# Will this change to a Trainium2 kernel pass its check?

The kernel runs 3 model parts in a row (dcn, ernie, nllbd) on the 8 cores of one Trainium2 chip. It is written with Tile and Bass and kept as a source tree under src/, which a build step joins into one file. The check builds it, runs it in the instruction-level simulator with the race detector on, and compares the outputs with a reference. The source before the change passes.

## The change

~~~diff
--- a/src/common/kit.py
+++ b/src/common/kit.py
@@ -16,6 +16,8 @@
         self.arena = Arena(sbuf, psum, slots, stages, SBUF_LIMIT)
         self.model.bank_of = self.arena.bank_of
         self.flags: set[str] = set()
+        self.chain = None
+        self.left: dict[str, float] = {}
         self.stream, self.pipeline = Stream(self, loads), Pipeline(self)
         self.sb, self.ring = self.arena.sb, self.arena.ring
         self.exchanges: dict[str, float] = {}
@@ -34,6 +36,7 @@
         self.log.append((stage, self.model.now))
         self.stream.pump()
     def stage(self, name: str, groups):
+        self.chain.left = self.left.get(name, self.chain.left)
         self.enter(name)
         yield from groups
         self.flags.add(name)
--- a/src/common/mm.py
+++ b/src/common/mm.py
@@ -1,6 +1,5 @@
 from src.common.dims import F32, P
 from src.common.model import FAST, LEAST, PE, Emptied
-from src.common.weave import DUMMY
 WARM_BANK = 5
 def busy(count: int, columns: int) -> float:
     return count * max(LEAST, columns * FAST)
@@ -24,7 +23,7 @@
     pairs = [(ones[:1, :tokens], row) for row in rows] + [(lhsT(k), weight(k)) for k in range(k_tiles)]
     return accumulate(nc, ps, pairs)
 def warm(kit, count: int = 1) -> None:
-    some, n = kit.sb("warm"), DUMMY
+    some, n = kit.sb("warm"), 256
     ps = kit.arena.bank(WARM_BANK, (P, n), F32, "ps_warm")
     accumulate(kit.nc, ps[:], [(some[:, :P], some[:])] * count)
 
--- a/src/common/weave.py
+++ b/src/common/weave.py
@@ -1,9 +1,7 @@
-from src.common.model import BAR, FAST, PE, is_ap
+from src.common.model import is_ap
 AFTER = "after"
 PATIENCE = 0.3
 SAME = 0.12
-DUMMY = 256
-SPARE = 1.08
 def straight(groups):
     while True:
         try:
@@ -13,6 +11,7 @@
 class Chain:
     def __init__(self, name: str, groups):
         self.name, self.groups, self.done, self.group = name, groups, False, None
+        self.left = 0.0
     def trace(self) -> None:
         self.group = next(self.groups, None)
         self.done = self.group is None
@@ -21,24 +20,27 @@
         if engine == AFTER:
             return 0.0 if rest[0] in flags else float("inf")
         return max([model.free[engine]] + [model.when_written(x) if is_ap(x) else x.when_free(model) for x in rest[1:]])
-def weave(model, chains: list[Chain], flags: set, warm, between) -> None:
+def weave(kit, chains: list[Chain]) -> None:
+    model = kit.model
+    def trace(chain: Chain) -> None:
+        kit.chain = chain
+        chain.trace()
+        kit.net.send_deferred()
     for chain in chains:
-        chain.trace()
+        trace(chain)
     while any(not c.done for c in chains):
-        waiting = [(c.start(model, flags), rank, c) for rank, c in enumerate(chains) if not c.done]
-        start, rank, chain = min(waiting, key=lambda w: w[:2])
-        assert start < float("inf"), [(c.name, c.group) for _, _, c in waiting]
+        waiting = sorted(((c.start(model, kit.flags), -c.left, i) for i, c in enumerate(chains) if not c.done))
+        start, left, i = waiting[0]
+        chain = chains[i]
+        assert start < float("inf"), [(c.name, c.group) for c in chains]
         engine, *rest = chain.group
         if engine != AFTER:
-            for other_start, other_rank, other in waiting:
-                patience = min(PATIENCE, rest[0]) if other.group[0] == engine else SAME
-                if other_rank < rank and other_start < start + patience:
-                    start, rank, chain = other_start, other_rank, other
+            rivals = [w for w in waiting if w[1] < left and chains[w[2]].group[0] != AFTER]
+            for other_start, _, j in sorted(rivals, key=lambda w: w[1]):
+                patience = min(PATIENCE, rest[0]) if chains[j].group[0] == engine else SAME
+                if other_start < start + patience:
+                    start, chain = other_start, chains[j]
                     break
             model.now = start
-        if chain.group[0] == PE:
-            while model.free[PE] + DUMMY * FAST + 0.05 < start and model.work(start) < SPARE * BAR:
-                warm()
-        chain.trace()
-        between()
+        trace(chain)
 
--- a/src/plan.py
+++ b/src/plan.py
@@ -6,21 +6,21 @@
 from src.nllbd import plan as nllbd
 LONG = [
     ("dcn.in", 0, 8), ("dcn.c0", 8, 13), ("dcn.d1", 12, 22), ("dcn.d2", 21, 36), ("dcn.c1", 25, 36),
-    ("dcn.d3", 35, 40), ("dcn.c2", 39, 52), ("ernie.norm", 51, 63), ("nllbd.mem", 60, 65), ("ernie.qkv.a", 62, 73),
-    ("ernie.attn.a", 70, 77), ("ernie.o.a", 74, 79), ("ernie.x1.a", 76, 88), ("ernie.up.a", 85, 98),
-    ("ernie.down.a", 95, 101), ("ernie.out.a", 98, 107), ("nllbd.in", 104, 117), ("nllbd.qkv", 114, 119),
-    ("nllbd.attn", 116, 122), ("nllbd.o", 119, 133), ("nllbd.cq", 130, 137), ("nllbd.cattn", 134, 142),
-    ("nllbd.co", 139, 153), ("nllbd.up", 150, 158), ("nllbd.down", 155, 161), ("nllbd.out", 158, 198),
-    ("end", 197, 198),
+    ("dcn.d3", 35, 40), ("dcn.c2", 39, 52), ("ernie.norm", 51, 63), ("nllbd.mem", 60, 66), ("ernie.qkv.a", 63, 75),
+    ("ernie.attn.a", 72, 79), ("ernie.o.a", 76, 82), ("ernie.x1.a", 79, 94), ("ernie.up.a", 91, 117),
+    ("ernie.down.a", 114, 123), ("ernie.out.a", 120, 131), ("nllbd.in", 128, 150), ("nllbd.qkv", 147, 152),
+    ("nllbd.attn", 149, 156), ("nllbd.o", 153, 179), ("nllbd.cq", 176, 187), ("nllbd.cattn", 184, 192),
+    ("nllbd.co", 189, 202), ("nllbd.up", 199, 208), ("nllbd.down", 205, 211), ("nllbd.out", 208, 214),
+    ("end", 214, 214),
 ]
 HEAVY = [
-    ("ernie.attn.e", 77, 89), ("ernie.attn.b", 86, 107), ("ernie.attn.c", 104, 128), ("ernie.x1.b", 125, 148),
-    ("ernie.x1.c", 145, 175), ("ernie.out.b", 172, 189), ("ernie.out.c", 186, 200), ("end.fill", 197, 198),
+    ("ernie.attn.e", 74, 88), ("ernie.attn.b", 85, 104), ("ernie.attn.c", 101, 123), ("ernie.x1.b", 120, 146),
+    ("ernie.x1.c", 143, 175), ("ernie.out.b", 172, 197), ("ernie.out.c", 194, 217), ("end.fill", 214, 214),
 ]
 LIGHT = [
-    ("nllbd.ckv", 62, 77), ("ernie.qkv.e", 74, 80), ("ernie.qkv.b", 77, 89), ("ernie.qkv.c", 86, 107),
-    ("ernie.o.b", 104, 128), ("ernie.o.c", 125, 148), ("ernie.up.b", 145, 169), ("ernie.down.b", 166, 175),
-    ("ernie.up.c", 172, 183), ("ernie.down.c", 180, 198),
+    ("nllbd.ckv", 83, 84), ("ernie.qkv.e", 63, 77), ("ernie.qkv.b", 74, 97), ("ernie.qkv.c", 94, 104),
+    ("ernie.o.b", 101, 119), ("ernie.o.c", 116, 146), ("ernie.up.b", 143, 169), ("ernie.down.b", 166, 175),
+    ("ernie.up.c", 172, 185), ("ernie.down.c", 182, 214),
 ]
 STAGES = [Stage(*s, chain) for chain, stages in enumerate((LONG, HEAVY, LIGHT)) for s in stages]
 FIRST, LAST = "dcn.in", "end"
@@ -40,7 +40,7 @@
         *held("ernie.hT.all.a", e["out"], n["vectors"][1:2], e["up"], e["down"]),
         *held("ernie.osum.in.a", n["narrow"][:2]),
         *held("ernie.h2T.all.a", n["narrow"][2:], n["own"]),
-        *held("nllbd.in", n["cross"], n["mlp"][:1]),
-        *held("nllbd.mix.own", n["mlp"][1:]),
+        *held("nllbd.in", n["cross"]),
+        *held("nllbd.mix.own", n["mlp"]),
     ]
 
--- a/src/schedule.py
+++ b/src/schedule.py
@@ -18,8 +18,16 @@
 from src.nllbd import mlp as nllbd_mlp
 OUTPUTS = {"out0": (4, SHARE), "out1.a": (1, SHARE // 2), "out1.e": (1, SHARE // 2), "out1.b": (1, SHARE), "out1.c": (1, SHARE)}
 EXCHANGES = {
-    "ernie.hT.all.a": (8.0, 12.0), "ernie.osum.in.a": (5.5, 5.0), "ernie.h2T.all.a": (5.0, 8.0), "ernie.part.in.a": (5.0, 3.5),
-    "nllbd.in": (4.0, 14.0), "nllbd.mix.own": (4.0, 16.0), "nllbd.mix.cross": (4.0, 14.0), "nllbd.part.in": (4.0, 2.0),
+    "ernie.hT.all.a": (8.5, 12.0), "ernie.osum.in.a": (6.0, 5.0), "ernie.h2T.all.a": (6.0, 8.0), "ernie.part.in.a": (6.0, 3.5),
+    "nllbd.in": (4.5, 14.0), "nllbd.mix.own": (4.5, 16.0), "nllbd.mix.cross": (4.5, 14.0), "nllbd.part.in": (4.0, 2.0),
+}
+LEFT = {
+    "ernie.norm": 200, "nllbd.mem": 90, "ernie.qkv.a": 100, "ernie.attn.a": 99, "ernie.o.a": 98, "ernie.x1.a": 78, "ernie.up.a": 70,
+    "ernie.out.a": 60, "nllbd.in": 56, "nllbd.qkv": 48, "nllbd.attn": 46, "nllbd.o": 38, "nllbd.cq": 33, "nllbd.cattn": 30,
+    "nllbd.co": 22, "nllbd.up": 18, "nllbd.down": 14, "nllbd.out": 7,
+    "ernie.attn.e": 95, "ernie.attn.b": 94, "ernie.attn.c": 85, "ernie.x1.b": 75, "ernie.x1.c": 60, "ernie.out.b": 20, "ernie.out.c": 14,
+    "nllbd.ckv": 40, "ernie.qkv.e": 96, "ernie.qkv.b": 97, "ernie.qkv.c": 90, "ernie.o.b": 84, "ernie.o.c": 72, "ernie.up.b": 54,
+    "ernie.down.b": 44, "ernie.up.c": 38, "ernie.down.c": 30,
 }
 def run(tc, ins, outs) -> None:
     with tc.sbuf_pool(name="sbuf", bufs=1) as sbuf, tc.psum_pool(name="psum", bufs=1) as psum, tc.manual_schedule():
@@ -30,8 +38,8 @@
         with exchange.opened(kit, landings) as kit.net:
             dcn(kit)
             kit.exchanges, kit.outputs = EXCHANGES, make_outputs(kit)
-            chains = [Chain("long", long_chain(kit)), Chain("heavy", heavy_chain(kit)), Chain("light", light_chain(kit))]
-            weave(kit.model, chains, kit.flags, lambda: warm(kit), kit.net.send_deferred)
+            kit.left = LEFT
+            weave(kit, [Chain("long", long_chain(kit)), Chain("heavy", heavy_chain(kit)), Chain("light", light_chain(kit))])
             kit.enter("end.fill")
             kit.outputs["out1.c"].send()
             kit.outputs["out1.c"].own()
@@ -82,7 +90,6 @@
     tail.finish(kit, sums)
 def long_chain(kit):
     high, stage, landed = kit.ring(6, 2), kit.stage, kit.net.landed
-    wide = kit.ring(6, 2, more=(3, 4))
     y0, y1a = kit.outputs["out0"], kit.outputs["out1.a"]
     kit.hooks = {
         "ernie.osum.in.a": [lambda: ernie_enter.gather(kit, 2)],
@@ -95,8 +102,8 @@
     yield PE, 0.2
     kit.vec.turn("nllbd.turned", kit.ring(7, 1))
     yield from stage("nllbd.mem", memory.turned(kit, kit.ring(0, 2)))
-    yield from stage("ernie.qkv.a", qkv.run(kit, wide, QUERIES["a"]))
-    yield from stage("ernie.attn.a", attention.attend(kit, "a", (0,), kit.ring(3, 2), kit.ring(6, 1), kit.ring(7, 1)))
+    yield from stage("ernie.qkv.a", qkv.run(kit, high, QUERIES["a"]))
+    yield from stage("ernie.attn.a", attention.attend(kit, "a", (0,), high, high, high))
     yield from stage("ernie.o.a", oproj.run(kit, high, A))
     yield from stage("ernie.x1.a", oproj.norm(kit, high, A))
     yield PE, 0.2
@@ -150,14 +157,14 @@
         kit.outputs[name].finish()
     yield from stage("ernie.out.c", ernie_leave.run(kit, low, C))
 def light_chain(kit):
-    ring, stage, landed = kit.ring(3, 2), kit.stage, kit.net.landed
+    ring, stage, landed = kit.ring(3, 3), kit.stage, kit.net.landed
     yield AFTER, "nllbd.mem"
-    yield from stage("nllbd.ckv", memory.products(kit, kit.ring(0, 2)))
-    yield AFTER, "ernie.attn.a"
     yield from stage("ernie.qkv.e", qkv.run(kit, ring, QUERIES["e"]))
     for name in "bc":
         yield from landed(f"ernie.hT.all.{name}")
         yield from stage(f"ernie.qkv.{name}", qkv.run(kit, ring, QUERIES[name]))
+        if name == "b":
+            yield from stage("nllbd.ckv", memory.products(kit, ring))
     for c in (B, C):
         yield AFTER, f"ernie.attn.{c.name}"
         yield from stage(f"ernie.o.{c.name}", oproj.run(kit, ring, c))
~~~

## Review

The diff moves the stage numbers in src/plan.py, replaces PSUM rings in src/schedule.py and re-orders the weave. Stage numbers name when tiles are live, so the first question is what src/plan.py turns them into and what else it passes along.

~~~text
$ cat -n src/plan.py | sed -n '1,60p'
1	from dataclasses import replace
2	from src.common import consts
3	from src.common.arena import Stage
4	from src.dcn import plan as dcn
5	from src.ernie import plan as ernie
6	from src.nllbd import plan as nllbd
7	LONG = [
8	    ("dcn.in", 0, 8), ("dcn.c0", 8, 13), ("dcn.d1", 12, 22), ("dcn.d2", 21, 36), ("dcn.c1", 25, 36),
9	    ("dcn.d3", 35, 40), ("dcn.c2", 39, 52), ("ernie.norm", 51, 63), ("nllbd.mem", 60, 65), ("ernie.qkv.a", 62, 73),
10	    ("ernie.attn.a", 70, 77), ("ernie.o.a", 74, 79), ("ernie.x1.a", 76, 88), ("ernie.up.a", 85, 98),
11	    ("ernie.down.a", 95, 101), ("ernie.out.a", 98, 107), ("nllbd.in", 104, 117), ("nllbd.qkv", 114, 119),
12	    ("nllbd.attn", 116, 122), ("nllbd.o", 119, 133), ("nllbd.cq", 130, 137), ("nllbd.cattn", 134, 142),
13	    ("nllbd.co", 139, 153), ("nllbd.up", 150, 158), ("nllbd.down", 155, 161), ("nllbd.out", 158, 198),
14	    ("end", 197, 198),
15	]
16	HEAVY = [
17	    ("ernie.attn.e", 77, 89), ("ernie.attn.b", 86, 107), ("ernie.attn.c", 104, 128), ("ernie.x1.b", 125, 148),
18	    ("ernie.x1.c", 145, 175), ("ernie.out.b", 172, 189), ("ernie.out.c", 186, 200), ("end.fill", 197, 198),
19	]
20	LIGHT = [
21	    ("nllbd.ckv", 62, 77), ("ernie.qkv.e", 74, 80), ("ernie.qkv.b", 77, 89), ("ernie.qkv.c", 86, 107),
22	    ("ernie.o.b", 104, 128), ("ernie.o.c", 125, 148), ("ernie.up.b", 145, 169), ("ernie.down.b", 166, 175),
23	    ("ernie.up.c", 172, 183), ("ernie.down.c", 180, 198),
24	]
25	STAGES = [Stage(*s, chain) for chain, stages in enumerate((LONG, HEAVY, LIGHT)) for s in stages]
26	FIRST, LAST = "dcn.in", "end"
27	GROUPS = [*dcn.GROUPS, *ernie.GROUPS, *nllbd.GROUPS]
28	LANDING = "dcn.in"
29	LANDINGS = [s.name for s in (*dcn.landings(LANDING), *ernie.landings(LANDING), *nllbd.landings(LANDING))]
30	def slots():
31	    shared = [*consts.slots(FIRST, LAST, "ernie.qkv.c", "ernie.norm"), *(slot for group in GROUPS for slot in group.slots())]
32	    return shared + dcn.slots() + dcn.landings(LANDING) + ernie.slots() + ernie.landings(LANDING) + nllbd.slots() + nllbd.landings(LANDING)
33	def loads():
34	    d, e, n = dcn.loads(), ernie.loads(), nllbd.loads()
35	    held = lambda event, *groups: [replace(load, after=event) for group in groups for load in group]
36	    return [
37	        *d["c0"], *d["cols"],
38	        *held("dcn.x", d["d1"][:1]), *d["d1"][1:], *d["d2"][:1], *d["c1"], *d["d2"][1:], *d["d3"], *d["rows"][:1], *d["c2"], *d["rows"][1:],
39	        *e["cols"], *e["rope"], *n["vectors"][:1], *n["vectors"][2:], *e["heads"], *n["memory"],
40	        *held("ernie.hT.all.a", e["out"], n["vectors"][1:2], e["up"], e["down"]),
41	        *held("ernie.osum.in.a", n["narrow"][:2]),
42	        *held("ernie.h2T.all.a", n["narrow"][2:], n["own"]),
43	        *held("nllbd.in", n["cross"], n["mlp"][:1]),
44	        *held("nllbd.mix.own", n["mlp"][1:]),
45	    ]
~~~

Lines 25 to 45 show that each tuple becomes a Stage with a chain index; they do not show how lifetimes follow. The new plan puts nllbd.ckv at 83 to 84, inside ernie.qkv.b at 74 to 97. How does the imported Stage in src/common/arena.py decide overlap, placement and waits?

~~~text
$ cat -n src/common/arena.py | sed -n '1,80p'
1	from dataclasses import dataclass
2	from src.common.dims import BANK, BANKS, P, size_of
3	ALIGN = 32
4	MARGINS = ((16.0, 20.0), (12.0, 15.0), (8.0, 15.0), (5.0, 12.0), (1.0, 10.0))
5	@dataclass(frozen=True)
6	class Stage:
7	    name: str
8	    start: float
9	    end: float
10	    chain: int = 0
11	@dataclass(frozen=True)
12	class Slot:
13	    name: str
14	    shape: tuple
15	    dtype: object
16	    born: str
17	    dies: str
18	    copies: int = 1
19	    @property
20	    def stride(self) -> int:
21	        n = size_of(self.dtype)
22	        for d in self.shape[1:]:
23	            n *= d
24	        return -(-n // ALIGN) * ALIGN
25	    @property
26	    def nbytes(self) -> int:
27	        return self.stride * self.copies
28	def place(slots: list[Slot], stages: list[Stage], margins=MARGINS[-1]) -> tuple[dict[str, int], int]:
29	    near, far = margins
30	    at = {s.name: (i, s) for i, s in enumerate(stages)}
31	    life = {}
32	    for s in slots:
33	        (a, born), (b, dies) = at[s.born], at[s.dies]
34	        assert s.name not in life and born.start <= dies.end, s.name
35	        life[s.name] = (a, born, b, dies)
36	    def before(x, y) -> bool:
37	        (_, _, end, dies), (start, born, _, _) = x, y
38	        if dies.chain == born.chain:
39	            return end < start and dies.end + near <= born.start
40	        return dies.end + far <= born.start
41	    def apart(x, y) -> bool:
42	        return before(x, y) or before(y, x)
43	    done: list[tuple[int, int, tuple]] = []
44	    offsets = {}
45	    for slot in sorted(slots, key=lambda s: (-s.nbytes, life[s.name][0], life[s.name][2])):
46	        mine = life[slot.name]
47	        busy = sorted((lo, hi) for lo, hi, other in done if not apart(mine, other))
48	        start = 0
49	        for lo, hi in busy:
50	            if start + slot.nbytes <= lo:
51	                break
52	            start = max(start, hi)
53	        offsets[slot.name] = start
54	        done.append((start, start + slot.nbytes, mine))
55	    return offsets, max(hi for _, hi, _ in done)
56	class Ring:
57	    def __init__(self, arena: "Arena", first: int, count: int, more: tuple = ()):
58	        assert first + count <= BANKS
59	        self.arena, self.banks, self.count, self.turn = arena, [*range(first, first + count), *more], count + len(more), 0
60	    def next(self, shape, dtype, name: str = "ps"):
61	        nbytes = size_of(dtype)
62	        for d in shape[1:]:
63	            nbytes *= d
64	        wide = -(-nbytes // BANK)
65	        if self.turn % self.count + wide > self.count:
66	            self.turn = 0
67	        bank = self.banks[self.turn % self.count]
68	        self.turn = (self.turn + wide) % self.count
69	        return self.arena.bank(bank, shape, dtype, name)
70	class Arena:
71	    def __init__(self, sbuf, psum, slots: list[Slot], stages: list[Stage], limit: int):
72	        self.sbuf, self.psum = sbuf, psum
73	        self.slots = {s.name: s for s in slots}
74	        for margins in MARGINS:
75	            self.offsets, self.total = place(slots, stages, margins)
76	            if self.total <= limit:
77	                break
78	        assert self.total <= limit, f"the plan takes {self.total} bytes of a partition, {limit} are there"
79	        self.tiles: dict[tuple[str, int], object] = {}
80	        self.bank_of: dict[str, int] = {}
~~~

Lines 36 to 40 of src/common/arena.py show reuse permitted by planned stage numbers, with an index condition within a chain; no run-time event is checked there. Rings at lines 60 to 69 rotate blindly. What do lines 80 onward do when a tile or bank is taken over by another, and which waits or releases result?

~~~text
$ cat -n src/common/arena.py | sed -n '80,130p'
80	        self.bank_of: dict[str, int] = {}
81	    def sb(self, name: str, copy: int = 0):
82	        slot = self.slots[name]
83	        copy %= slot.copies
84	        if (name, copy) not in self.tiles:
85	            offset = self.offsets[name] + copy * slot.stride
86	            tile = self.sbuf.tile(list(slot.shape), slot.dtype, offset=offset, name=f"{name.replace('.', '_')}_{copy}")
87	            self.tiles[name, copy] = tile
88	        return self.tiles[name, copy]
89	    def bank(self, bank: int, shape, dtype, name: str):
90	        assert shape[0] <= P
91	        tile = self.psum.tile(list(shape), dtype, offset=bank * BANK, name=name)
92	        self.bank_of[tile[:].tensor.name] = bank
93	        return tile
94	    def ring(self, first: int, count: int, more: tuple = ()) -> Ring:
95	        return Ring(self, first, count, more)
~~~

The diff hunk at long_chain hands one two-bank ring, high, to attention three times, and light takes banks 3 to 5. Which banks does the long chain of src/schedule.py use, and in what order do its first stages stand?

~~~text
$ cat -n src/schedule.py | sed -n '24,103p'
24	def run(tc, ins, outs) -> None:
25	    with tc.sbuf_pool(name="sbuf", bufs=1) as sbuf, tc.psum_pool(name="psum", bufs=1) as psum, tc.manual_schedule():
26	        kit = Kit(tc, ins, outs, sbuf, psum, plan.STAGES, plan.slots(), plan.loads())
27	        kit.vec = Vectors(kit, plan.GROUPS)
28	        landings = {name: kit.sb(name)[:] for name in plan.LANDINGS}
29	        landings |= {name: outputs.landing(kit, name, *sizes) for name, sizes in OUTPUTS.items()}
30	        with exchange.opened(kit, landings) as kit.net:
31	            dcn(kit)
32	            kit.exchanges, kit.outputs = EXCHANGES, make_outputs(kit)
33	            chains = [Chain("long", long_chain(kit)), Chain("heavy", heavy_chain(kit)), Chain("light", light_chain(kit))]
34	            weave(kit.model, chains, kit.flags, lambda: warm(kit), kit.net.send_deferred)
35	            kit.enter("end.fill")
36	            kit.outputs["out1.c"].send()
37	            kit.outputs["out1.c"].own()
38	            nllbd_leave.finish(kit)
39	            kit.outputs["out1.c"].finish(fence=True)
40	        kit.enter("end")
41	        print("LOG", kit.model.free[PE], [(n, round(t, 1)) for n, t in kit.log])
42	def make_outputs(kit) -> dict:
43	    y0, ya, yb, yc = (kit.sb(name) for name in ("dcn.y", "ernie.y.a", "ernie.y.b", "ernie.y.c"))
44	    half, out = SHARE // 2, lambda name, *args, **more: outputs.Output(kit, name, *args, **more)
45	    every = [
46	        out("out0", y0[:], 0, 0, blocks=4, pieces=4),
47	        out("out1.a", ya[:], 1, 0, part=(1, 2)),
48	        out("out1.e", yb[:half, :], 1, 0, part=(0, 2)),
49	        out("out1.b", yb[half:, :], 1, 1),
50	        out("out1.c", yc[:], 1, 2),
51	    ]
52	    return {o.name: o for o in every}
53	def dcn(kit) -> None:
54	    consts.make(kit)
55	    dcn_enter.load(kit)
56	    kit.enter("dcn.in")
57	    warm(kit, 38)
58	    turns = kit.ring(2, 4)
59	    dcn_enter.turned(kit, turns, 0)
60	    kit.enter("dcn.c0")
61	    tiles = cross.start(kit, kit.ring(0, 2))
62	    dcn_enter.turned(kit, turns, 1)
63	    dcn_enter.own_channels(kit)
64	    kit.vec.turn("dcn.cols", kit.ring(6, 1))
65	    cross.run(kit, 0, tiles)
66	    kit.enter("dcn.d1")
67	    deep.first(kit, kit.ring(2, 4))
68	    kit.enter("dcn.d2")
69	    sums = deep.start_second(kit, kit.ring(2, 2))
70	    kit.enter("dcn.c1")
71	    cross.run(kit, 1, pairs.banks(kit.ring(0, 2), 4))
72	    deep.second(kit, sums)
73	    kit.enter("dcn.d3")
74	    sums = deep.last(kit, kit.ring(4, 4))
75	    kit.enter("dcn.c2")
76	    tail.cross(kit, kit.ring(0, 4))
77	    tail.norm(kit)
78	    rope.double(kit)
79	    warm(kit, 22)
80	    kit.vec.turn("ernie.cols", kit.ring(3, 1))
81	    kit.model.reset()
82	    tail.finish(kit, sums)
83	def long_chain(kit):
84	    high, stage, landed = kit.ring(6, 2), kit.stage, kit.net.landed
85	    wide = kit.ring(6, 2, more=(3, 4))
86	    y0, y1a = kit.outputs["out0"], kit.outputs["out1.a"]
87	    kit.hooks = {
88	        "ernie.osum.in.a": [lambda: ernie_enter.gather(kit, 2)],
89	        "ernie.h2T.all.a": [lambda: y0.send(1)],
90	        "nllbd.in": [lambda: y0.send(1)],
91	        "nllbd.mix.own": [lambda: y0.send(2), lambda: y1a.send(1)],
92	    }
93	    yield from stage("ernie.norm", ernie_enter.run(kit, kit.ring(0, 4)))
94	    yield from rope.tables(kit, kit.ring(2, 2))
95	    yield PE, 0.2
96	    kit.vec.turn("nllbd.turned", kit.ring(7, 1))
97	    yield from stage("nllbd.mem", memory.turned(kit, kit.ring(0, 2)))
98	    yield from stage("ernie.qkv.a", qkv.run(kit, wide, QUERIES["a"]))
99	    yield from stage("ernie.attn.a", attention.attend(kit, "a", (0,), kit.ring(3, 2), kit.ring(6, 1), kit.ring(7, 1)))
100	    yield from stage("ernie.o.a", oproj.run(kit, high, A))
101	    yield from stage("ernie.x1.a", oproj.norm(kit, high, A))
102	    yield PE, 0.2
103	    kit.vec.turn("nllbd.norms", high)
~~~

Line 84 gives high banks 6 and 7; the old line 99 gave three roles banks 3 and 4, 6, and 7. Arena lines 81 to 93 place tiles by offset and issue no wait themselves. The diff hunks reach heavy and light chains: which banks and AFTER waits do they name?

~~~text
$ cat -n src/schedule.py | sed -n '103,182p'
103	    kit.vec.turn("nllbd.norms", high)
104	    yield from stage("ernie.up.a", mlp.up(kit, high, A))
105	    yield from stage("ernie.down.a", mlp.down(kit, high, A))
106	    y0.own()
107	    yield from stage("ernie.out.a", ernie_leave.run(kit, high, A))
108	    yield from stage("nllbd.in", nllbd_enter.send(kit))
109	    yield from nllbd_enter.begin(kit)
110	    yield from narrow.norm(kit, high, kit.sb("nllbd.in"), "a", parts=2)
111	    yield from stage("nllbd.qkv", narrow.qkv(kit, high))
112	    yield from stage("nllbd.attn", attend.own(kit, high))
113	    banks = yield from residual.begin(kit, high, "o")
114	    yield from stage("nllbd.o", residual.run(kit, banks, "o", kit.sb("nllbd.in")))
115	    yield from stage("nllbd.cq", narrow.norm(kit, high, kit.sb("nllbd.x"), "c"))
116	    yield from narrow.cross_q(kit, high)
117	    yield AFTER, "nllbd.ckv"
118	    yield from stage("nllbd.cattn", attend.cross(kit, high))
119	    banks = yield from residual.begin(kit, high, "co")
120	    yield from stage("nllbd.co", residual.run(kit, banks, "co", kit.sb("nllbd.x")))
121	    yield from stage("nllbd.up", narrow.norm(kit, high, kit.sb("nllbd.x"), "m"))
122	    yield from nllbd_mlp.up(kit, high)
123	    yield from stage("nllbd.down", nllbd_mlp.down(kit, high))
124	    y0.finish()
125	    y1a.own()
126	    y1a.finish()
127	    ps = yield from nllbd_leave.begin(kit, high)
128	    yield from stage("nllbd.out", nllbd_leave.run(kit, ps))
129	    kit.long_done = True
130	def heavy_chain(kit):
131	    low, stage, landed = kit.ring(0, 3), kit.stage, kit.net.landed
132	    rings = kit.ring(0, 2), kit.ring(2, 1), kit.ring(2, 1)
133	    yield AFTER, "ernie.qkv.e"
134	    yield from stage("ernie.attn.e", attention.attend(kit, "e", (1,), *rings))
135	    yield AFTER, "ernie.qkv.b"
136	    yield from stage("ernie.attn.b", attention.attend(kit, "b", (2, 3), *rings))
137	    yield AFTER, "ernie.qkv.c"
138	    yield from stage("ernie.attn.c", attention.attend(kit, "c", (4, 5), *rings))
139	    for c in (B, C):
140	        yield from landed(f"ernie.osum.in.{c.name}")
141	        yield from stage(f"ernie.x1.{c.name}", oproj.norm(kit, low, c))
142	    yield from landed("ernie.part.in.b")
143	    yield from stage("ernie.out.b", ernie_leave.run(kit, low, B))
144	    for name in ("out1.e", "out1.b"):
145	        yield POOL, 0.1
146	        kit.outputs[name].send()
147	        kit.outputs[name].own()
148	    yield from landed("ernie.part.in.c")
149	    for name in ("out1.e", "out1.b"):
150	        kit.outputs[name].finish()
151	    yield from stage("ernie.out.c", ernie_leave.run(kit, low, C))
152	def light_chain(kit):
153	    ring, stage, landed = kit.ring(3, 2), kit.stage, kit.net.landed
154	    yield AFTER, "nllbd.mem"
155	    yield from stage("nllbd.ckv", memory.products(kit, kit.ring(0, 2)))
156	    yield AFTER, "ernie.attn.a"
157	    yield from stage("ernie.qkv.e", qkv.run(kit, ring, QUERIES["e"]))
158	    for name in "bc":
159	        yield from landed(f"ernie.hT.all.{name}")
160	        yield from stage(f"ernie.qkv.{name}", qkv.run(kit, ring, QUERIES[name]))
161	    for c in (B, C):
162	        yield AFTER, f"ernie.attn.{c.name}"
163	        yield from stage(f"ernie.o.{c.name}", oproj.run(kit, ring, c))
164	    for c in (B, C):
165	        yield from landed(f"ernie.h2T.all.{c.name}")
166	        yield from stage(f"ernie.up.{c.name}", mlp.up(kit, ring, c))
167	        yield from stage(f"ernie.down.{c.name}", mlp.down(kit, ring, c))
~~~

Plan line 32 joins ernie.slots() into the slots to be placed, line 34 takes ernie.loads() for the loads, and arena lines 36 to 40 rely on the born and dies names. Which ernie slots are born or die at a stage whose number or order the diff moved?

~~~text
$ cat -n src/ernie/plan.py | sed -n '1,80p'
1	from src.common.arena import Slot
2	from src.common.dims import BF16, CORES, D, F32, HALF, KD, P, SHARE
3	from src.common.stream import blocks
4	from src.common.vectors import Group
5	from src.ernie import rope
6	from src.ernie.config import A, BLOCKS, C, CHUNKS, HEADS, HIDDEN, MINE, PARTS, QUERIES, TOKENS
7	GROUPS = [Group("ernie.cols", {"ernie_g_a": D, "ernie_g_m": D}, "dcn.in", "dcn.c2", "ernie.x1.c")]
8	KH = HIDDEN // P
9	WIDE = SHARE * CORES
10	def query_slots(q) -> list[Slot]:
11	    at = lambda name: f"ernie.{name}.{q.name}"
12	    n = WIDE if q.keys else CORES * q.share
13	    return [
14	        Slot(at("raw"), (P, n), BF16, at("qkv"), at("qkv"), copies=3),
15	        Slot(at("rope"), (P, n), BF16, at("qkv"), at("qkv"), copies=4),
16	        *([Slot(at("vT"), (P, n), BF16, at("qkv"), at("qkv"))] if q.keys else []),
17	    ]
18	def attention_slots(name: str, keys: int) -> list[Slot]:
19	    at = lambda part: f"ernie.{part}.{name}"
20	    return [
21	        Slot(at("p"), (P, 1, keys * P), BF16, at("attn"), at("attn"), copies=3),
22	        Slot(at("pT"), (P, keys, HEADS, P), BF16, at("attn"), at("attn"), copies=2),
23	        Slot(at("sm"), (P, 3, 1), F32, at("attn"), at("attn"), copies=4),
24	    ]
25	def chunk_slots(c) -> list[Slot]:
26	    at = lambda name: f"ernie.{name}.{c.name}"
27	    first_mix = {"a": "ernie.attn.a", "b": "ernie.attn.e", "c": "ernie.attn.c"}[c.name]
28	    return [
29	        Slot(at("mix"), (P, HEADS, CORES, c.share), BF16, first_mix, at("o")),
30	        Slot(at("osum"), (P, CORES, KD, c.share), BF16, at("o"), at("x1")),
31	        Slot(at("x1T"), (P, KD, c.share), F32, at("x1"), at("out")),
32	        Slot(at("x1g"), (P, KD, c.share), F32, at("x1"), at("x1")),
33	        Slot(at("sq"), (P, KD, c.share), BF16, at("x1"), at("x1")),
34	        Slot(at("ms"), (c.share, 1), F32, at("x1"), at("x1")),
35	        Slot(at("diag"), (c.share, c.share), F32, at("x1"), at("x1")),
36	        Slot(at("h2T"), (P, KD, c.share), BF16, at("x1"), at("up")),
37	        Slot(at("th"), (P, c.tokens), F32, at("up"), at("up"), copies=2),
38	        Slot(at("act"), (P, c.tokens), F32, at("up"), at("up"), copies=2),
39	        Slot(at("hidT"), (P, KH, c.tokens), BF16, at("up"), at("down")),
40	        Slot(at("part"), (P, CORES, KD, c.share), BF16, at("down"), at("out")),
41	        Slot(at("yT"), (P, KD, c.share), BF16, at("out"), at("out")),
42	        Slot(at("y"), (c.share, D), BF16, at("out"), "end" if c is A else "end.fill"),
43	    ]
44	def landings(born: str) -> list[Slot]:
45	    out = [Slot(f"ernie.hT.all.{name}", (P, CORES, KD, SHARE), BF16, born, f"ernie.qkv.{last}") for name, last in zip("abc", "ebc")]
46	    for c in CHUNKS:
47	        at = lambda name: f"ernie.{name}.{c.name}"
48	        out += [
49	            Slot(at("osum.in"), (P, CORES, KD, c.share), BF16, born, at("x1")),
50	            Slot(at("h2T.all"), (P, CORES, KD, c.share), BF16, born, at("up")),
51	            Slot(at("part.in"), (P, CORES, KD, c.share), BF16, born, at("out")),
52	        ]
53	    return out
54	def slots() -> list[Slot]:
55	    qkv, attn = "ernie.qkv.c", "ernie.attn.c"
56	    out = [slot for q in QUERIES.values() for slot in query_slots(q)] + [slot for c in CHUNKS for slot in chunk_slots(c)]
57	    out += [slot for name, keys in (("a", 2), ("e", 2), ("b", 4), ("c", BLOCKS)) for slot in attention_slots(name, keys)]
58	    return out + [
59	        *(Slot(f"ernie.hT.{name}", (P, KD, SHARE), BF16, "ernie.norm", "ernie.attn.a") for name in "abc"[:PARTS]),
60	        Slot("ernie.wq", (P, KD, HEADS * P), BF16, "dcn.in", qkv),
61	        Slot("ernie.wk", (P, KD, P), BF16, "dcn.in", qkv),
62	        Slot("ernie.wv", (P, KD, P), BF16, "dcn.in", qkv),
63	        Slot("ernie.wo", (P, HEADS, D), BF16, "dcn.c2", f"ernie.o.{C.name}"),
64	        Slot("ernie.wg", (P, KD, HIDDEN), BF16, "ernie.norm", f"ernie.up.{C.name}"),
65	        Slot("ernie.wu", (P, KD, HIDDEN), BF16, "ernie.norm", f"ernie.up.{C.name}"),
66	        Slot("ernie.wd", (P, KH, D), BF16, "dcn.c2", f"ernie.down.{C.name}"),
67	        Slot("ernie.cs", (P, 2, BLOCKS, 64), BF16, "dcn.in", "ernie.norm"),
68	        Slot("ernie.cs2", (P, 2, BLOCKS, 64, 2), BF16, "dcn.c2", "ernie.norm"),
69	        Slot("ernie.cosT", (P, TOKENS), BF16, "ernie.norm", qkv),
70	        Slot("ernie.sinT", (P, TOKENS), BF16, "ernie.norm", qkv),
71	        Slot("ernie.y0T", (P, KD, MINE), BF16, "ernie.norm", f"ernie.x1.{C.name}"),
72	        Slot("ernie.y0g", (P, KD, MINE), F32, "ernie.norm", "ernie.norm"),
73	        Slot("ernie.junk", (P, HALF), BF16, "dcn.c2", "dcn.c2", copies=2),
74	        Slot("ernie.ss", (P, 2), F32, "dcn.c2", "ernie.norm"),
75	        Slot("ernie.diag", (P, MINE), F32, "ernie.norm", "ernie.norm"),
76	        Slot("ernie.qT", (P, HEADS, TOKENS), BF16, "ernie.qkv.a", attn),
77	        Slot("ernie.kT", (P, TOKENS), BF16, "ernie.qkv.a", attn),
78	        Slot("ernie.v", (P, BLOCKS, P), BF16, "ernie.qkv.a", attn),
79	    ]
80	def loads():
~~~

The diff moves nllbd.ckv behind ernie.qkv.b, and src/plan.py line 32 also joins nllbd.slots(). Which nllbd slots name nllbd.mem, nllbd.ckv or later stages as birth or death, and which landings live beside them?

~~~text
$ cat -n src/nllbd/plan.py | sed -n '1,80p'
1	from src.common.arena import Slot
2	from src.common.dims import BF16, CORES, D, F32, KD, P
3	from src.common.stream import blocks, whole
4	from src.common.vectors import Group
5	from src.nllbd.config import HEADS, HIDDEN, MEM_BLOCKS, MEMORY, TOKENS
6	GROUPS = [
7	    Group("nllbd.turned", {f"nllbd_b_{n}": P for n in ("q", "k", "cq", "ck")}, "dcn.in", "ernie.norm", "nllbd.cq"),
8	    Group("nllbd.norms", {**{f"nllbd_{v}_{n}": D for n in "acm" for v in "gb"}, "nllbd_b_up": HIDDEN}, "ernie.qkv.a", "ernie.up.a", "nllbd.up"),
9	    Group("nllbd.rows", {"nllbd_b_cv": P, "nllbd_b_v": P, "nllbd_b_o": D, "nllbd_b_co": D, "nllbd_b_down": P}, "dcn.in", "", "nllbd.down"),
10	]
11	KH = HIDDEN // P
12	def slots() -> list[Slot]:
13	    narrow = {"wq": "qkv", "wk": "qkv", "wv": "qkv", "wcq": "cq", "wck": "ckv", "wcv": "ckv"}
14	    return [Slot(f"nllbd.{n}", (P, KD, P), BF16, "ernie.o.a" if last != "ckv" else "dcn.c2", f"nllbd.{last}") for n, last in narrow.items()] + [
15	        Slot("nllbd.wo", (P, KD, D), BF16, "ernie.up.a", "nllbd.o"),
16	        Slot("nllbd.wco", (P, KD, D), BF16, "nllbd.attn", "nllbd.co"),
17	        Slot("nllbd.wup", (P, KD, HIDDEN), BF16, "nllbd.in", "nllbd.up"),
18	        Slot("nllbd.wd", (P, KH, D), BF16, "nllbd.in", "nllbd.down"),
19	        Slot("nllbd.mem", (P, MEM_BLOCKS, D), BF16, "dcn.c2", "nllbd.mem"),
20	        Slot("nllbd.memT", (P, KD, MEMORY), BF16, "nllbd.mem", "nllbd.ckv"),
21	        Slot("nllbd.ckT", (P, MEMORY), BF16, "nllbd.ckv", "nllbd.cattn"),
22	        Slot("nllbd.cv", (P, MEM_BLOCKS, P), BF16, "nllbd.ckv", "nllbd.cattn"),
23	        Slot("nllbd.x", (TOKENS, D), F32, "nllbd.o", "nllbd.out"),
24	        Slot("nllbd.stat", (TOKENS, 4, 6), F32, "nllbd.in", "nllbd.up"),
25	        Slot("nllbd.mv", (TOKENS, 2), F32, "nllbd.in", "nllbd.up"),
26	        Slot("nllbd.rstd", (TOKENS, 1), F32, "nllbd.in", "nllbd.up"),
27	        Slot("nllbd.h", (TOKENS, D), BF16, "nllbd.in", "nllbd.up"),
28	        Slot("nllbd.hT", (P, KD, TOKENS), BF16, "nllbd.in", "nllbd.up"),
29	        Slot("nllbd.qT", (P, TOKENS), BF16, "nllbd.qkv", "nllbd.cattn"),
30	        Slot("nllbd.kT", (P, TOKENS), BF16, "nllbd.qkv", "nllbd.attn"),
31	        Slot("nllbd.v", (TOKENS, P), BF16, "nllbd.qkv", "nllbd.attn"),
32	        Slot("nllbd.p", (TOKENS, HEADS, MEMORY), BF16, "nllbd.attn", "nllbd.cattn"),
33	        Slot("nllbd.pT", (P, HEADS, MEM_BLOCKS, TOKENS), BF16, "nllbd.attn", "nllbd.cattn"),
34	        Slot("nllbd.sm", (TOKENS, 3, HEADS), F32, "nllbd.attn", "nllbd.cattn"),
35	        Slot("nllbd.mix", (P, TOKENS), BF16, "nllbd.attn", "nllbd.cattn"),
36	        Slot("nllbd.hidT", (P, KH, TOKENS), BF16, "nllbd.up", "nllbd.down"),
37	        Slot("nllbd.part", (TOKENS, D), BF16, "nllbd.down", "nllbd.out"),
38	        Slot("nllbd.last", (TOKENS, P), BF16, "nllbd.out", "end"),
39	    ]
40	def landings(born: str) -> list[Slot]:
41	    return [
42	        Slot("nllbd.in", (P, D), BF16, born, "nllbd.o"),
43	        Slot("nllbd.mix.own", (P, CORES, TOKENS), BF16, born, "nllbd.o"),
44	        Slot("nllbd.mix.cross", (P, CORES, TOKENS), BF16, born, "nllbd.co"),
45	        Slot("nllbd.part.in", (TOKENS, CORES, P), BF16, born, "nllbd.out"),
46	        Slot("nllbd.last.all", (TOKENS, CORES, P), BF16, born, "end"),
47	    ]
48	def loads():
49	    narrow = lambda n: blocks(f"nllbd.w{n}", f"nllbd_w_{n}", KD, 0, P)
50	    mem = lambda kit: kit.ins["nllbd_mem"].rearrange("(b p) d -> p b d", p=P)
51	    memory = [narrow("ck"), narrow("cv"), whole("nllbd.mem", mem)]
52	    return {
53	        "vectors": [g.load() for g in GROUPS],
54	        "memory": memory,
55	        "narrow": [narrow(n) for n in ("q", "k", "v", "cq")],
56	        "own": [blocks("nllbd.wo", "nllbd_w_o", KD, 0, D)],
57	        "cross": [blocks("nllbd.wco", "nllbd_w_co", KD, 0, D)],
58	        "mlp": [blocks("nllbd.wup", "nllbd_w_up", KD, 0, HIDDEN), blocks("nllbd.wd", "nllbd_w_down", KH, 0, D)],
59	    }
~~~

The nllbd slots show memT, wck and wcv dying at nllbd.ckv, 84. The light lines show ernie.qkv.e formerly waited on ernie.attn.a; now on nllbd.mem. hT.a to c die at ernie.attn.a, ernie line 59. Who uses ernie.hT.all.a, who sends hT, and where are sends deferred?

~~~text
$ grep -rnE 'landed|hT\.|deferred|warm\(|kit\.left|kit\.chain|long_done|DUMMY|SPARE|def enter|def open|def send|weave|\.when_free|ps_free|exchanges' src
src/ernie/shares.py:28:    landed = kit.sb(f"ernie.{name}.in.{c.name}")
src/ernie/shares.py:30:    yield from in_units(kit.nc, ps, ps[:], [(kit.sb("ident")[:], landed[:, r, :, :]) for r in range(CORES)], KD * c.share)
src/ernie/plan.py:45:    out = [Slot(f"ernie.hT.all.{name}", (P, CORES, KD, SHARE), BF16, born, f"ernie.qkv.{last}") for name, last in zip("abc", "ebc")]
src/ernie/plan.py:59:        *(Slot(f"ernie.hT.{name}", (P, KD, SHARE), BF16, "ernie.norm", "ernie.attn.a") for name in "abc"[:PARTS]),
src/ernie/enter.py:36:        nc.vector.tensor_tensor(out=kit.sb(f"ernie.hT.{'abc'[part]}")[:], in0=gained[:, :, cols], in1=over, op=ALU.mult)
src/ernie/enter.py:38:            yield POOL, 0.1, kit.sb("ernie.hT.a")[:]
src/ernie/enter.py:43:    kit.net.gather(f"ernie.hT.all.{name}", kit.sb(f"ernie.hT.{name}")[:], "R p k t -> S p R k t", fill=part > 0)
src/ernie/qkv.py:7:    nc, wq, v, every = kit.nc, kit.sb("ernie.wq"), kit.sb("ernie.v"), kit.sb(f"ernie.hT.all.{'abc'[q.part]}")
src/nllbd/enter.py:4:def send(kit):
src/schedule.py:8:from src.common.weave import AFTER, Chain, weave
src/schedule.py:21:    "ernie.hT.all.a": (8.0, 12.0), "ernie.osum.in.a": (5.5, 5.0), "ernie.h2T.all.a": (5.0, 8.0), "ernie.part.in.a": (5.0, 3.5),
src/schedule.py:32:            kit.exchanges, kit.outputs = EXCHANGES, make_outputs(kit)
src/schedule.py:34:            weave(kit.model, chains, kit.flags, lambda: warm(kit), kit.net.send_deferred)
src/schedule.py:57:    warm(kit, 38)
src/schedule.py:79:    warm(kit, 22)
src/schedule.py:84:    high, stage, landed = kit.ring(6, 2), kit.stage, kit.net.landed
src/schedule.py:129:    kit.long_done = True
src/schedule.py:131:    low, stage, landed = kit.ring(0, 3), kit.stage, kit.net.landed
src/schedule.py:140:        yield from landed(f"ernie.osum.in.{c.name}")
src/schedule.py:142:    yield from landed("ernie.part.in.b")
src/schedule.py:148:    yield from landed("ernie.part.in.c")
src/schedule.py:153:    ring, stage, landed = kit.ring(3, 2), kit.stage, kit.net.landed
src/schedule.py:159:        yield from landed(f"ernie.hT.all.{name}")
src/schedule.py:165:        yield from landed(f"ernie.h2T.all.{c.name}")
src/dcn/tail.py:5:from src.common.weave import straight
src/common/mm.py:3:from src.common.weave import DUMMY
src/common/mm.py:26:def warm(kit, count: int = 1) -> None:
src/common/mm.py:27:    some, n = kit.sb("warm"), DUMMY
src/common/kit.py:21:        self.exchanges: dict[str, float] = {}
src/common/kit.py:28:        self.long_done = False
src/common/kit.py:31:    def enter(self, stage: str) -> None:
src/common/outputs.py:13:    def send(self, count: int = 99) -> None:
src/common/weave.py:5:DUMMY = 256
src/common/weave.py:6:SPARE = 1.08
src/common/weave.py:23:        return max([model.free[engine]] + [model.when_written(x) if is_ap(x) else x.when_free(model) for x in rest[1:]])
src/common/weave.py:24:def weave(model, chains: list[Chain], flags: set, warm, between) -> None:
src/common/weave.py:40:            while model.free[PE] + DUMMY * FAST + 0.05 < start and model.work(start) < SPARE * BAR:
src/common/weave.py:41:                warm()
src/common/exchange.py:7:from src.common.weave import AFTER
src/common/exchange.py:26:        self.deferred: list = []
(51 lines in all)
~~~

src/ernie/qkv.py line 7 reads hT.all, and enter.py line 43 hands hT to kit.net.gather with fill for later parts. exchange.py line 26 holds a deferred list. PSUM turnover, the memT lifetime, reuse of the hT source and the trigger order are open. What do gather, landed and send_deferred issue, and do they wait by count when ernie.qkv.e runs early?

~~~text
$ cat -n src/common/exchange.py | sed -n '14,93p'
14	    return PhysicalAddress.from_phys(logical_to_physical_core_id(logical, arm.node_id_4), node_id=arm.node_id_4)
15	def target(arm, rank: int) -> dict:
16	    pa = address(arm, rank)
17	    return {"pid": pa.pnc, "routing_id": pa.rid, "dma_engine_mask": get_dma_mask_from_physical(arm.pa.phys, pa.phys)}
18	def incoming(arm, rank: int) -> int:
19	    return get_dma_mask_from_physical(address(arm, rank).phys, arm.pa.phys).bit_count()
20	class Exchange:
21	    def __init__(self, kit, cc, landings: dict):
22	        self.kit, self.cc, self.landings = kit, cc, landings
23	        self.sem = dict(zip(landings, cc.sems, strict=True))
24	        self.rings_free = 0.0
25	        self.next_send = float("inf")
26	        self.deferred: list = []
27	    def _touch(self, name: str):
28	        some = self.landings[name]
29	        while len(some.shape) > 2:
30	            some = some[:, 0]
31	        return self.kit.nc.gpsimd.tensor_copy(out=self.kit.sb("fence")[:1, :1], in_=some[:1, :1])
32	    def send_deferred(self) -> None:
33	        while self.deferred and (self.kit.long_done or self.kit.model.now < self.next_send - AHEAD):
34	            name, src, form = self.deferred.pop(0)
35	            self._send(name, src, form)
36	    def _send(self, name: str, src, form: dict) -> None:
37	        model, out, sem = self.kit.model, self.landings[name], self.sem[name]
38	        inc = self.cc.remote_dma_broadcast_einops(out, src, remote_sem=sem, **form)
39	        self.cc.wait_inc(sem, inc, acquire=[out])
40	        start = max(model.free[POOL], model.when_written(src))
41	        model.free[POOL] = start + 0.05
42	        nbytes = out.nbytes() / RATE
43	        if name in self.kit.exchanges:
44	            took, until = self.kit.exchanges[name]
45	            arrival = start + took + 0.5 * max(0.0, self.rings_free - start)
46	            self.next_send = arrival + until
47	        else:
48	            arrival = max(start, self.rings_free) + nbytes + FIXED
49	        self.rings_free = max(start, self.rings_free) + nbytes
50	        model.arrives(out, arrival)
51	        self.kit.flags.add(f"{name}.sent")
52	    def _broadcast(self, name: str, src, fill: bool, **form) -> None:
53	        if fill:
54	            self.deferred.append((name, src, form))
55	            self.send_deferred()
56	            return
57	        self._send(name, src, form)
58	        if name in self.kit.exchanges:
59	            self.kit.event(name, self._touch(name))
60	            for send in self.kit.hooks.get(name, []):
61	                send()
62	    def gather(self, name: str, src, pattern: str, sizes=None, fill: bool = False) -> None:
63	        self._broadcast(name, src, fill, repeat=pattern, sizes=sizes)
64	    def scatter(self, name: str, src, pattern: str, sizes=None, fill: bool = False) -> None:
65	        self._broadcast(name, src, fill, rearrange=pattern, sizes=sizes)
66	    def landed(self, name: str):
67	        if f"{name}.sent" not in self.kit.flags:
68	            yield AFTER, f"{name}.sent"
69	    def swap_pairs(self, name: str, pieces: list) -> None:
70	        out, sem = self.landings[name], self.sem[name]
71	        for arm in self.kit.tc.SwitchCoreId([ARM]):
72	            for piece, src in pieces:
73	                self.cc.remote_dma(piece(out), src, remote_sem=sem, **target(arm, arm.logical % CORES ^ 1))
74	        self.cc.wait_inc(sem, ALL_ENGINES * len(pieces), acquire=[out])
75	    def to_first(self, name: str, piece, src) -> None:
76	        sem = self.sem[name]
77	        for arm in self.kit.tc.SwitchCoreId([ARM]):
78	            rank = arm.logical % CORES
79	            if rank:
80	                self.cc.remote_dma(piece(rank), src, remote_sem=sem, **target(arm, 0))
81	        self.rings_free = max(self.kit.model.now, self.rings_free) + (CORES - 1) * src.nbytes() / RATE
82	    def end_first(self, name: str, pieces: int) -> None:
83	        out, sem = self.landings[name], self.sem[name]
84	        for arm in self.kit.tc.SwitchCoreId([ARM]):
85	            if arm.logical % CORES == 0:
86	                self.cc.wait_inc(sem, pieces * sum(incoming(arm, r) for r in range(1, CORES)), acquire=[out])
87	@contextmanager
88	def opened(kit, landings: dict):
89	    with kit.tc.collective(replica_groups=GROUPS, shared_outs=list(landings.values()), sems=len(landings)) as cc:
90	        yield Exchange(kit, cc, landings)
~~~

The shared ring of the new ernie.attn.a is open; that call passes high three times where the old one used four distinct banks in three roles. How does the attend function of src/ernie/attention.py, named in the diff as attention.attend, allocate and hold its PSUM tiles across yields?

~~~text
$ cat -n src/ernie/attention.py | sed -n '1,75p'
1	from src.common.dims import BF16, F32, HALF, P, spans
2	from src.common.mm import busy, turn
3	from src.common.model import DVE, PE, SCALAR, Emptied
4	from src.common.softmax import divide, peak, powers
5	from src.ernie.config import HEADS, home, keys_of
6	ONE = slice(0, 1)
7	def scores(kit, ps, head: int, block: int) -> None:
8	    nc, width, masks, kT = kit.nc, keys_of(block) * P, kit.sb("masks"), kit.sb("ernie.kT")
9	    q = kit.sb("ernie.qT")[:, head, block * P : (block + 1) * P]
10	    mask = (masks[:, 0::2, :], masks[:, 1:3, :])[block] if block < 2 else masks[:, 0, :]
11	    masked = slice(width - (2 * P if block < 2 else P), width)
12	    nc.tensor.matmul(ps[:, masked], lhsT=kit.sb("ident")[:], rhs=mask, start=True, stop=False)
13	    nc.tensor.matmul(ps[:, masked], lhsT=q, rhs=kT[:, masked], start=False, stop=True)
14	    for a, n in spans(masked.start, HALF):
15	        nc.tensor.matmul(ps[:, a : a + n], lhsT=q, rhs=kT[:, a : a + n], start=True, stop=True)
16	def attend(kit, name: str, blocks, for_scores, for_turns, for_mix):
17	    nc, v = kit.nc, kit.sb("ernie.v")
18	    tile = lambda part, i: kit.sb(f"ernie.{part}.{name}", i)
19	    def begin(i: int, block: int, head: int):
20	        width = keys_of(block) * P
21	        ps = for_scores.next((P, 1, width), F32)
22	        yield PE, busy(1, width + P), Emptied(ps), kit.sb("ernie.qT")[:, head, block * P : (block + 1) * P], kit.sb("ernie.kT")[:, :width]
23	        scores(kit, ps[:, 0, :], head, block)
24	        probs, stats = tile("p", i)[:, :, :width], tile("sm", i)
25	        yield DVE, 0.07 + width / 960, ps[:]
26	        peak(kit, ps, stats, ONE)
27	        yield SCALAR, 0.3 + width / 1200, stats[:, 0, :]
28	        powers(kit, ps, probs, stats, 0)
29	        return i, block, head, probs
30	    def turned(i: int, block: int, head: int, probs):
31	        yield DVE, 0.5, tile("sm", i)[:, 1, :]
32	        divide(kit, probs, tile("sm", i), ONE)
33	        n = keys_of(block)
34	        back = for_turns.next((P, n, P), BF16)
35	        yield PE, busy(n, P), Emptied(back), probs
36	        for k in range(n):
37	            turn(kit, back[:, k, :], probs[:, 0, k * P : (k + 1) * P], P)
38	        on_dve = head == 1 and block < 2
39	        yield (DVE if on_dve else SCALAR), 0.1 + n * P / 1200, back[:]
40	        copy = nc.vector.tensor_copy if on_dve else nc.scalar.copy
41	        copy(out=tile("pT", block)[:, :n, head, :], in_=back[:])
42	    def mixed(block: int):
43	        pT, n = tile("pT", block), keys_of(block)
44	        chunk, cores, cols = home(block)
45	        ps = for_mix.next((P, HEADS, P), F32)
46	        yield PE, busy(n, 2 * P), Emptied(ps), pT[:, :n, :, :], v[:, :n, :]
47	        for k in range(n):
48	            nc.tensor.matmul(ps[:], lhsT=v[:, k, :], rhs=pT[:, k, :, :], start=k == 0, stop=k == n - 1)
49	        yield DVE, 0.42, ps[:]
50	        out = kit.sb(f"ernie.mix.{chunk.name}")[:, :, cores, cols]
51	        nc.vector.tensor_copy(out=out, in_=ps[:].rearrange("p h (s q) -> p h s q", s=cores.stop - cores.start))
52	    before, to_mix = None, None
53	    units = [(block, head) for block in blocks for head in range(HEADS)]
54	    for i, unit in enumerate([*units, None]):
55	        this = (yield from begin(i, *unit)) if unit else None
56	        if before:
57	            yield from turned(*before)
58	        if to_mix is not None:
59	            yield from mixed(to_mix)
60	        to_mix = before[1] if before and before[2] == HEADS - 1 else None
61	        before = this
62	    yield from mixed(to_mix)
~~~

Attention.py lines 19 to 51 consume each PSUM tile within its helper, and lines 52 to 62 run the helpers one after another, so one ring can likely serve three roles. Exchange lines 39 and 66 to 68 give a wait per landing and a sent flag. A new risk: ernie.attn.e waits for flag ernie.qkv.e, while kT and v may be written in qkv.a. Which parts does qkv.run write, and in what order?

~~~text
$ cat -n src/ernie/qkv.py | sed -n '1,75p'
1	from src.common.dims import ACT, BF16, CORES, F32, KD, P, SHARE
2	from src.common.mm import busy, in_units, turn
3	from src.common.model import DVE, PE, SCALAR, Emptied
4	from src.ernie import rope
5	from src.ernie.config import HEADS, SCALE
6	def run(kit, ring, q):
7	    nc, wq, v, every = kit.nc, kit.sb("ernie.wq"), kit.sb("ernie.v"), kit.sb(f"ernie.hT.all.{'abc'[q.part]}")
8	    qT, kT, wide = kit.sb("ernie.qT"), kit.sb("ernie.kT"), SHARE * CORES
9	    all_cols = slice(q.part * wide, (q.part + 1) * wide)
10	    def of_keys(k: int):
11	        tokens = every[:, :, k, :]
12	        return tokens.rearrange("p r (e u) -> p e r u", e=2) if q.part == 0 else tokens
13	    def project(weight, rhs, n: int):
14	        ps = ring.next((P, n), F32)
15	        yield from in_units(nc, ps, ps[:], [(weight[:, k, :], rhs(k)) for k in range(KD)], n)
16	        return ps
17	    of_queries = lambda k: every[:, :, k, q.start : q.start + q.share]
18	    heads = [(wq[:, :, m * P : (m + 1) * P], of_queries, q.cols, qT[:, m, q.cols], SCALE) for m in range(HEADS)]
19	    keys = [(kit.sb("ernie.wk")[:], of_keys, all_cols, kT[:, all_cols], 1.0)]
20	    finish = None
21	    for i, (weight, rhs, cols, out, scale) in enumerate(keys * q.keys + heads):
22	        n = cols.stop - cols.start
23	        ps = yield from project(weight, rhs, n)
24	        raw = kit.sb(f"ernie.raw.{q.name}", i)[:, :n]
25	        yield SCALAR, 0.35, ps[:]
26	        nc.scalar.activation(out=raw, in_=ps[:], func=ACT.Copy, scale=scale)
27	        if finish:
28	            yield from finish
29	        yield DVE, 0.4, raw
30	        finish = rope.turn_pairs(kit, ring, raw, out, cols, q.name, 2 * i)
31	    if q.keys:
32	        vT = kit.sb(f"ernie.vT.{q.name}")
33	        ps = yield from project(kit.sb("ernie.wv")[:], of_keys, wide)
34	        yield SCALAR, 0.38, ps[:]
35	        nc.scalar.copy(out=vT[:], in_=ps[:])
36	    yield from finish
37	    if q.keys:
38	        back = ring.next((P, 2, P), BF16)
39	        yield PE, busy(2, P), Emptied(back), vT[:]
40	        for j in range(2):
41	            turn(kit, back[:, j, :], vT[:, j * P : (j + 1) * P], P)
42	        yield DVE, 0.3, back[:]
43	        nc.vector.tensor_copy(out=v[:, 2 * q.part : 2 * q.part + 2, :], in_=back[:])
~~~

Qkv.py lines 31 to 43 write v last, and lines 18 to 22 add keys before heads when q.keys. So with no keys ernie.qkv.e could be the shorter stage, and its flag alone admits ernie.attn.e. What are the QUERIES, HEADS and share values, and what gates slots?

~~~text
$ grep -rnE 'QUERIES( =|: )|^HEADS|Query\(|class Query|^(AHEAD|FAST|LEAST|BAR|SHARE|HALF|CORES|D|KD|PARTS|BLOCKS|CHUNKS|TOKENS|MEMORY)\b.*=|def (when_written|when_free|pump|work|home|keys_of|turn_pairs|in_units|products)|\.written|self\.(waiting|queue|entered|events|loads|after)|\.after|\.born|written\.get' src
src/ernie/config.py:3:PARTS = 3
src/ernie/config.py:5:TOKENS = CORES * MINE
src/ernie/config.py:6:BLOCKS = TOKENS // P
src/ernie/config.py:7:HEADS = 2
src/ernie/config.py:28:CHUNKS = (A, B, C)
src/ernie/config.py:40:QUERIES = {q.name: q for q in (Queries("a", 0, 0, 16, True), Queries("e", 0, 16, 16, False), Queries("b", 1, 0, 32, True), Queries("c", 2, 0, 32, True))}
src/ernie/config.py:41:def keys_of(block: int) -> int:
src/ernie/config.py:43:def home(block: int):
src/ernie/rope.py:27:def turn_pairs(kit, ring, raw, out, cols, name: str, turn: int):
src/nllbd/config.py:1:TOKENS = 96
src/nllbd/config.py:2:MEMORY = 384
src/nllbd/config.py:4:HEADS = 2
src/nllbd/memory.py:15:def products(kit, ring):
src/nllbd/residual.py:6:PARTS = 4
src/dcn/cross.py:6:def products(kit, layer: int) -> list:
src/dcn/config.py:1:TOKENS = 128
src/dcn/config.py:2:BLOCKS = 4
src/common/model.py:6:FAST, SLOW = 1 / 1920, 1 / 1200
src/common/model.py:7:LEAST = 0.026
src/common/model.py:19:    def when_free(self, model) -> float:
src/common/model.py:27:        self.written: dict[str, list] = {}
src/common/model.py:47:    def when_written(self, ap) -> float:
src/common/model.py:48:        return self._last(self.written, self._where(ap))
src/common/model.py:56:        self.put(self.written, self._where(ap), time, "")
src/common/model.py:61:            start = max(start, self._last(self.written, place, engine))
src/common/model.py:63:            start = max(start, self._last(self.written, place, engine), self._last(self.read, place, engine))
src/common/model.py:70:            self.put(self.written, place, end, engine)
src/common/model.py:71:    def work(self, until: float) -> float:
src/common/mm.py:12:def in_units(nc, ps, out, pairs, columns: int, unit: float = 0.6, first: bool = True, last: bool = True):
src/common/kit.py:15:        self.entered: set[str] = set()
src/common/kit.py:33:        self.entered.add(stage)
src/common/kit.py:41:        return self.arena.slots[slot].born in self.entered
src/common/arena.py:33:        (a, born), (b, dies) = at[s.born], at[s.dies]
src/common/dims.py:3:CORES = 8
src/common/dims.py:5:SHARE = 32
src/common/dims.py:7:D = 1024
src/common/dims.py:8:KD = D // P
src/common/dims.py:11:HALF = 512
src/common/stream.py:13:        self.kit, self.waiting, self.count = kit, list(loads), 0
src/common/stream.py:16:    def pump(self) -> None:
(49 lines in all)
~~~

The grep showed query shares 16, 16, 32 and 32, keys in all queries but e, HEADS 2, and a gate on entered stages in kit.py line 41. It did not show the whole bodies of the model, the load stream, rope.turn_pairs or memory.products.

## Verdict

1. The change re-times SBUF lifetimes, replaces rank by the left value, frees ernie.qkv.e from ernie.attn.a, moves nllbd.ckv behind ernie.qkv.b, and changes PSUM rings.
2. Shared ring in ernie.attn.a: four banks were split by role before. attention.py lines 19 to 51 allocate and consume each tile within one helper, so two banks suffice. qkv.py lines 23 to 43 also read each shown tile before the next shown allocation.
3. nllbd.ckv is planned at 83 to 84, yet runs between qkv.b and qkv.c. memT, wck and wcv die there. The first stages from 94 on, one per chain, are qkv.c (same chain, later), attn.c (after flag qkv.c), and long's down.a at 114. The last rests on timing, likely ample.
4. kT and v: the old flag ernie.attn.a implied qkv.a was complete. Now attn.e waits for qkv.e alone. Query a has priority 100 against 96, and mixed reads v after both heads' scores, so the writes are likely traced first. This weighs most and stays open.
5. hT.all.a dies at qkv.e, 77, beyond qkv.a at 75. Each landing has its own semaphore, exchange.py line 23, and each send through lines 37 to 39 waits on it.
6. Later weight loads, total memory and deferred sends depend on unread code; they stay open. No firing fault was found, so a pass is likeliest.

Forecast: passes.

## The check

~~~text
tile_stack_dcn_ernie_nllbd.py: 43 modules, 1957 lines
Relative error of output 0 in the simulator: 3.301e-03
Relative error of output 1 in the simulator: 4.540e-03
Relative error of output 2 in the simulator: 5.549e-03
1 passed
~~~

## What the pass rests on

The check passed, though a pass does not show why; whether qkv.a's writes precede ernie.attn.e was left open. The flag ernie.qkv.e is the one wait heavy has before attn.e in the listed schedule. The grep pointed to when_written and _last: what start does the model in src/common/model.py give a tile nothing has written?

~~~text
$ cat -n src/common/model.py | sed -n '12,75p'
12	    n = 1
13	    for size in ap.shape[1:]:
14	        n *= size
15	    return n
16	class Emptied:
17	    def __init__(self, tile):
18	        self.tile = tile[:]
19	    def when_free(self, model) -> float:
20	        return model.when_read(self.tile)
21	class Model:
22	    def __init__(self):
23	        self.bank_of: dict[str, int] = {}
24	        self.reset()
25	    def reset(self) -> None:
26	        self.free = dict.fromkeys(ENGINES, 0.0)
27	        self.written: dict[str, list] = {}
28	        self.read: dict[str, list] = {}
29	        self.matmuls = [(-WINDOW, 0.0, 2 * BAR)]
30	        self.now = 0.0
31	    def _where(self, ap) -> tuple[str, int, int]:
32	        name, size, (pitch, _), *dims = ap.tensor.name, size_of(ap.dtype), *ap.ap
33	        if isinstance(ap.offset, int):
34	            lo = ap.offset % pitch if pitch else ap.offset
35	            hi = lo + sum(step * (count - 1) for step, count in dims) + 1
36	        else:
37	            lo, hi = 0, pitch
38	        if name in self.bank_of:
39	            base = self.bank_of[name] * BANK
40	            return "psum", base + lo * size, base + hi * size
41	        return name, lo * size, hi * size
42	    @staticmethod
43	    def _last(table: dict, place, engine: str = "") -> float:
44	        key, lo, hi = place
45	        times = [t + (SYNC if who != engine else 0.0) for a, b, t, who in table.get(key, ()) if a < hi and lo < b]
46	        return max(times, default=0.0)
47	    def when_written(self, ap) -> float:
48	        return self._last(self.written, self._where(ap))
49	    def when_read(self, ap) -> float:
50	        return self._last(self.read, self._where(ap))
51	    def put(self, table: dict, place, time: float, engine: str) -> None:
52	        key, lo, hi = place
53	        rest = [x for x in table.get(key, ()) if not (lo <= x[0] and x[1] <= hi and x[2] <= time)]
54	        table[key] = [*rest, (lo, hi, time, engine)]
55	    def arrives(self, ap, time: float) -> None:
56	        self.put(self.written, self._where(ap), time, "")
57	    def run(self, engine: str, took: float, outs: list, ins: list, columns_: tuple = ()) -> None:
58	        ins, outs = [self._where(x) for x in ins], [self._where(x) for x in outs]
59	        start = self.free[engine]
60	        for place in ins:
61	            start = max(start, self._last(self.written, place, engine))
62	        for place in outs:
63	            start = max(start, self._last(self.written, place, engine), self._last(self.read, place, engine))
64	        if engine == PE:
65	            took = self._matmul(start, took, *columns_)
66	        end = self.free[engine] = start + took
67	        for place in ins:
68	            self.put(self.read, place, end, engine)
69	        for place in outs:
70	            self.put(self.written, place, end, engine)
71	    def work(self, until: float) -> float:
72	        since = until - WINDOW
73	        return sum(n * (min(end, until) - max(start, since)) / (end - start) for start, end, n in self.matmuls if end > since)
74	    def _matmul(self, start: float, passes: float, n: int, rows: int) -> float:
75	        self.matmuls = [m for m in self.matmuls if m[1] > start - WINDOW]
~~~

Model lines 44 to 48 give a never-written tile the time 0.0, so the model does not hold back a reader; that leaves the flag ernie.qkv.e before attn.e. Whether the build itself refuses a read of a tile not yet written decides the form of failure. Do the library sources carry such a check or message?

~~~text
$ grep -rnE 'uninitialized|never written|unwritten|before (it is|being|any) writ|read before|not been written|no writer' lib/concourse
(library or docs, not printed)
~~~

The grep pointed to a parameter check_uninitialized_reads, True by default, in bass_interp_rust.pyi line 453 and timeline_sim.py line 176; those lines showed no build refusal. Heavy's first wait is now lowered from ernie.qkv.e to nllbd.mem, which still precedes its use of banks 0 to 2. Does attention then read before the projections have written?

The heavy chain's AFTER wait for ernie.qkv.e keeps ernie.attn.e from being issued before the projection of query e, which writes its columns of ernie.qT; it does not by itself cover kT, which query a writes. The model gives unwritten tiles the time 0.0. With the wait lowered to nllbd.mem, the score matmuls of block 1 should be issued while ernie.hT.all.a is still in flight, and read bytes of ernie.qT that no projection has written.

~~~diff
--- a/src/schedule.py
+++ b/src/schedule.py
@@ -137,7 +137,7 @@
 def heavy_chain(kit):
     low, stage, landed = kit.ring(0, 3), kit.stage, kit.net.landed
     rings = kit.ring(0, 2), kit.ring(2, 1), kit.ring(2, 1)
-    yield AFTER, "ernie.qkv.e"
+    yield AFTER, "nllbd.mem"
     yield from stage("ernie.attn.e", attention.attend(kit, "e", (1,), *rings))
     yield AFTER, "ernie.qkv.b"
     yield from stage("ernie.attn.b", attention.attend(kit, "b", (2, 3), *rings))
~~~

bad read: the build likely succeeds, and the simulator stops in a score matmul of ernie.attn.e on PE, since ernie.qT or ernie.kT is uninitialized or still holds bytes of another tensor.

~~~text
tile_stack_dcn_ernie_nllbd.py: 43 modules, 1957 lines
E   concourse.bass_interp.WorkerFailure: Worker process crashed during simulation: 1 (exit code 1), 2 (exit code 1), 3 (exit code 1), 4 (exit code 1), 5 (exit code 1), 7 (exit code 1), 8 (exit code 1)
E   Worker 1 raised RuntimeError: Attempt to read data for sbuf tensor ernie_qT_0_4053 (id: 102) accessed memory that's potentially conflicting with
E     - dcn_d3_0_0_230 (debug: Some(OpDebugInfo(OpDebugInfoData { op_name: None, tensorizer_id: None, filename: Some("tile_stack_dcn_ernie_nllbd.py"), lineno: Some(111), bass_funcname: Some("common_arena__Arena.sb"), kernel_name: Some("test_tile_stack_dcn_ernie_nllbd:timed_kernel"), 
E    [len(self.mem_ids) = 233]
E   caused by RuntimeError: in instruction I-11489: OpDebugInfo(OpDebugInfoData { op_name: None, tensorizer_id: None, filename: Some("tile_stack_dcn_ernie_nllbd.py"), lineno: Some(228), bass_funcname: Some("common_model__Engine.__getattr__.<locals>.timed"), kernel_name: Some("test_tile_stack_dcn_ernie_nllbd:timed_kernel"), 
E   (The other workers' errors are in this exception's `raised`, and on stderr.)
1 failed
~~~

## Why

In src/schedule.py the heavy chain yields AFTER "ernie.qkv.e" before ernie.attn.e, and stage in src/common/kit.py adds that flag once the groups of ernie.qkv.e are through. The change keeps this wait, although ernie.qkv.e itself no longer waits for ernie.attn.a. With the wait lowered to nllbd.mem, worker 1 raised on a read of ernie_qT_0 potentially conflicting with dcn_d3_0_0; with it kept, the check passed. This bears out the wait as a guard for ernie.qT. The runs do not isolate the order of query a's writes of ernie.kT and ernie.v, the priorities, the PSUM rings or the lifetime planned for nllbd.ckv.

In these runs the check held with ernie.attn.e released by the flag of its own query projection, and failed on a read of ernie.qT with it released by nllbd.mem.

Read before the verdict: src/plan.py:1-60, src/common/arena.py:1-80, src/common/arena.py:80-130, src/schedule.py:24-103, src/schedule.py:103-182, src/ernie/plan.py:1-80, src/nllbd/plan.py:1-80, src/common/exchange.py:14-93, src/ernie/attention.py:1-75, src/ernie/qkv.py:1-75.
